# Will this change to a Trainium2 kernel pass its check?

The kernel runs 3 model parts in a row (persimmon, moonl, qwen317) on the 8 cores of one Trainium2 chip. It is written with Tile and Bass and kept as a source tree under src/, which a build step joins into one file. The check builds it, runs it in the instruction-level simulator with the race detector on, and compares the outputs with a reference. The source before the change passes.

## The change

~~~diff
--- a/src/common/attend.py
+++ b/src/common/attend.py
@@ -53,10 +53,10 @@
             yield self.output(self.late_banks)
     def scores(self, u):
         job, pe = self.job, self.job.pe
-        u.banks = self.score_banks.next()
-        u.pair = u.banks[0].pair
+        banks = self.score_banks.next()
+        u.pair, u.banks = banks[0].pair, banks if u.keys > 512 else banks[:1]
         job.touch(u.pair, job.mem.table16, *self.view.operands[0])
-        hold(pe, u.banks[0].free, u.banks[1].free, *self.view.score_marks(u.tile))
+        hold(pe, *(b.free for b in u.banks), *self.view.score_marks(u.tile))
         for start in range(0, u.keys, 512):
             stop = min(start + 512, u.keys)
             terms = self.view.score_terms(u.head, u.tile, slice(start, stop))
@@ -74,7 +74,8 @@
         maxed = job.V.tick(job.dve.tensor_reduce(top, s, AX.X, Op.max, negate=True))
         hold(job.act, maxed, u.probs.free)
         u.exped = job.A.tick(job.act.activation(u.p, s, Act.Exp, bias=top, accum_out=u.total))
-        u.banks[0].free = u.banks[1].free = u.exped
+        for bank in u.banks:
+            bank.free = u.exped
     def flip(self, u):
         job, dve, pe = self.job, self.job.dve, self.job.pe
         hold(dve, u.exped)
--- a/src/persimmon/norm_in.py
+++ b/src/persimmon/norm_in.py
@@ -22,7 +22,7 @@
     return job.V.tick(dve.tensor_scalar(out[:], x[:], mean, scale, Op.subtract, Op.mult))
 def flip_half(job, half, normed, banks):
     m = job.mem
-    src, out = getattr(m, f"normed{half}"), getattr(m, f"flipped{half}")
+    src, out = getattr(m, f"normed{half}"), getattr(m, f"firstT{half}")
     job.touch(src, m.norm_cols)
     hold(job.dve, job.norm_cols_ready)
     hold(job.act, job.norm_cols_ready)
--- a/src/persimmon/opening.py
+++ b/src/persimmon/opening.py
@@ -38,31 +38,34 @@
         marks = norm_in.arrange(self.job, half)
         if half:
             plan.load_weights(self.job, marks[-2:])
-            plan.load_bias_rows(self.job)
         self.flipped.update(dict.fromkeys(range(3 * half, 3 * half + 3), marks))
     def banks(self, t):
-        return (self.mem.banks[7], self.mem.banks[6]) if t == 5 else (self.mem.banks[t % 3], self.mem.banks[3 + t % 3])
+        return (self.mem.banks[t], self.mem.banks[3 + t]) if t < 3 else (self.mem.banks[1], self.mem.banks[3])
     def all(self, t):
         self.full[t] = project(self.job, t, self.flipped[t], *self.banks(t))
+    def quarter(self, t, i):
+        self.full[t] = project(self.job, t, self.flipped[t], *self.banks(t), range(4 * i, 4 * i + 4))
     def begin(self, t):
         self.sets[t] = self.rotation.begin(t, self.full[t], *self.banks(t))
     def finish(self, t):
         self.rotation.finish(self.sets[t])
     def flip(self, t, bank):
         self.rotation.flip(t, self.sets[t], self.mem.banks[bank])
-    def projections(self, tiles, vectors):
-        for t in tiles:
-            self.all(t)
-            if t == 0:
-                self.spread(vectors)
-            if t == 1:
-                self.arrange(1)
-            self.begin(t)
-            if t:
-                self.finish(t - 1)
-            if t > 1:
-                self.flip(t - 2, 6 + t % 2)
-    def close(self, bank):
-        tables.columns(self.job, self.mem.banks[bank])
-        self.job.result([self.mem.hT], [self.sets[5].flipped])
+    def projections(self, vectors):
+        self.arrange(0)
+        self.all(0)
+        self.spread(vectors)
+        self.begin(0)
+        self.all(1)
+        self.arrange(1)
+        self.begin(1)
+        self.finish(0)
+        self.all(2)
+        self.begin(2)
+        self.finish(1)
+        self.flip(0, 7)
+        tables.columns(self.job, self.mem.banks[6])
+    def close(self):
+        plan.load_bias_rows(self.job, [self.sets[5].summed, self.sets[5].ready])
+        self.job.result([self.mem.hT], [self.full[5]])
 
--- a/src/persimmon/plan.py
+++ b/src/persimmon/plan.py
@@ -30,15 +30,15 @@
         put(f"squares{i}", (128, 8, 64), F32, 164864 + 2048 * i, (0, 0))
         put(f"crossed{i}", (128, 8, 32), F32, 168960 + 1024 * i, (0, 0))
         put(f"qkr{i}", (128, 512), BF16, 171008 + 1024 * i, (0, 0))
-        put(f"qk_sums{i}", (128, 16), F32, 192256 + 64 * i, (0, 0))
-    put("turn_a", (128, 6, 2, 64), F32, 186112, (0, 0))
-    put("turn_b", (128, 6, 2, 32), F32, 189184, (0, 0))
+        put(f"qk_sums{i}", (128, 16), F32, 180288 + 64 * i, (0, 1))
+    put("turn_a", (128, 6, 2, 64), F32, 206432, (0.5, 0.5))
+    put("turn_b", (128, 6, 2, 32), F32, 193536, (0.5, 0.5))
     put("angles", (128, 2, 6, 16), BF16, 177792, (0, 0))
     put("head_gain", (128, 2, 64), F32, 183744, (0, 0))
     put("small_rows", (1, 896), BF16, 184256, (0, 0))
     put("norm_cols16", (128, 2, 16), BF16, 179968, (0, 0))
     put("norm_cols", (128, 2, 16), F32, 180032, (0, 0))
-    put("qkv_bias", (128, 768), BF16, 190720, (0, 0))
+    put("qkv_bias", (128, 768), BF16, 195072, (0.5, 0.5))
     put("normed0", (48, 2048), BF16, 147456, (0, 0))
     put("normed1", (48, 2048), BF16, 173056, (0, 0))
     put("table32", (128, 560), F32, 181248, (0, 0))
@@ -50,15 +50,17 @@
     attend.place(mem, "p_", 173056, (1, 2))
     for i in range(3):
         put(f"send{i}", (128, 2048), BF16, 181248 + 4096 * i, (1, 10))
-    put("flipped0", (128, 16, 48), BF16, 193536, (0, 4))
-    put("flipped1", (128, 16, 48), BF16, 195072, (0, 4))
+    put("firstT0", (128, 16, 48), BF16, 193536, (0, 0))
+    put("firstT1", (128, 16, 48), BF16, 195072, (0, 0))
+    put("flipped0", (128, 16, 48), BF16, 193536, (1, 4))
+    put("flipped1", (128, 16, 48), BF16, 195072, (1, 4))
     put("rows0", (48, 2048), BF16, 196608, (0, 11))
     put("rows1", (48, 2048), BF16, 200704, (0, 11))
     for t, at in enumerate((39936, 45056, 124160, 173056, 98304, 102400)):
         put(f"page{t}", (128, 2048), BF16, at, (9, 9))
     put("table16", (128, 560), BF16, 204800, (0, 11))
     put("vec_cols", (128, 128), F32, 205920, (0, 11))
-    put("bias_rows", (33, 2048), BF16, 206432, (0, 7))
+    put("bias_rows", (33, 2048), BF16, 206432, (1, 7))
     put("ones", (33, 128), BF16, 211776, (0, 7))
     put("room", (128, 32), F32, 210528, (0, 11))
     put("room2", (128, 32), F32, 210656, (0, 11))
@@ -96,10 +98,10 @@
     rows, first = getattr(job.mem, f"rows{half}"), job.rank if batch.engine is job.sp else job.rank_on_act
     row = first * 16 + 128 * (3 * half + j)
     batch.load(rows[16 * j : 16 * j + 16, :], job.ins["persimmon_x"][bass.ds(row, 16), :])
-def load_bias_rows(job):
+def load_bias_rows(job, after):
     job.touch(job.mem.bias_rows)
     job.bias_row_marks = []
     for row, n in ((0, "b_o"), (32, "b_down")):
         b = job.ins[f"persimmon_{n}"].rearrange("(o c) -> o c", o=1)
-        job.bias_row_marks.append(job.stream.load(job.mem.bias_rows[row : row + 1, :], b))
+        job.bias_row_marks.append(job.stream.load(job.mem.bias_rows[row : row + 1, :], b, after))
 
--- a/src/persimmon/program.py
+++ b/src/persimmon/program.py
@@ -2,38 +2,49 @@
 from src.persimmon import attention, middle, mlp
 from src.persimmon.opening import Opening
 def opening(job, vectors, projected):
-    m, x = job.mem, job.exchange
+    m, x, waiting = job.mem, job.exchange, []
+    def step():
+        done = next(steps)
+        if done:
+            job.result([done[1]], done[2])
+            waiting.append(done[:2])
     with x.block([m.first0[:], m.first1[:]], sends=2):
         with job.section():
             first = Opening(job)
             first.norm(0)
-        x.gather(m.first0[:], m.flipped0[:])
+        x.gather(m.first0[:], m.firstT0[:])
         with job.section():
             first.norm(1)
-        x.gather(m.first1[:], m.flipped1[:])
+        x.gather(m.first1[:], m.firstT1[:])
     with job.section():
-        first.arrange(0)
-        first.projections(range(5), vectors)
+        first.projections(vectors)
         steps = attention.begin(job).tiles(range(6), job.send_rows)
         advance(steps, 2)
-        first.all(5)
+        for t in (3, 4, 5):
+            for i in range(4):
+                first.quarter(t, i)
+                step()
+                if i == 0:
+                    first.flip(t - 2, 7)
+                if i == 1:
+                    first.finish(t - 1)
+            first.begin(t)
         projected(first.full[5])
-        first.begin(5)
-        advance(steps, 1)
-        first.finish(4)
-        first.flip(3, 7)
-        advance(steps, 2)
+        step()
         first.flip(4, 7)
-        advance(steps, 1)
+        step()
         first.finish(5)
-        advance(steps, 2)
+        step()
+        step()
         first.flip(5, 7)
-        first.close(7)
-    return first.own, steps
-def attention_and_up(job, own, steps, raised):
+        first.close()
+    return first.own, steps, waiting
+def attention_and_up(job, own, steps, waiting, raised):
     m, x = job.mem, job.exchange
     received = m.numbered("recv", range(6))
-    for t in range(6):
+    for t, rows in waiting:
+        x.scatter(received[t][:], rows[:])
+    for t in range(len(waiting), 6):
         if t == 4:
             with job.section():
                 advance(steps, 1)
--- a/src/persimmon/qkv.py
+++ b/src/persimmon/qkv.py
@@ -1,10 +1,11 @@
 from src.common.order import hold
 from src.persimmon.config import BLOCKS, COLS
-def project(job, t, flipped, qk_bank, v_bank):
+def project(job, t, flipped, qk_bank, v_bank, blocks=range(BLOCKS)):
     m, pe = job.mem, job.pe
     job.touch(m.hT, m.wqkv, qk_bank.pair, v_bank.pair)
-    hold(pe, qk_bank.free, v_bank.free)
-    for k in range(BLOCKS):
+    if blocks.start == 0:
+        hold(pe, qk_bank.free, v_bank.free)
+    for k in blocks:
         hold(pe, flipped[k])
         if k % 8 == 0:
             hold(pe, *job.wqkv_marks[k // 8])
--- a/src/schedule.py
+++ b/src/schedule.py
@@ -17,9 +17,9 @@
         moonl_plan.load_gate_up(job, [mark])
         moonl_plan.load_attention(job, [mark])
     with job.tc.manual_schedule():
-        own, steps = persimmon_program.opening(job, VECTORS, lambda mark: moonl_plan.load_projections(job, [mark]))
+        opened = persimmon_program.opening(job, VECTORS, lambda mark: moonl_plan.load_projections(job, [mark]))
         with job.exchange.block([t[:] for t in buffers], sends=35):
-            persimmon_program.attention_and_up(job, own, steps, raised)
+            persimmon_program.attention_and_up(job, *opened, raised)
             units, steps, projected = handover.down_and_entry(job, TILES)
             moonl_program.attention_and_middle(job, TILES, steps, ending.cover(job))
             ending.run(job, projected, units.read)
~~~

## Review

The diff moves turn_a, turn_b, qkv_bias and qk_sums in src/persimmon/plan.py, adds firstT tiles on the flipped tiles' bytes and gives load_bias_rows an after argument. From the memory plan of that file: which tiles share bytes 193536 to 211776 with the moved tiles, and what do the phase pairs beside each offset say?

~~~text
$ cat -n src/persimmon/plan.py | sed -n '1,80p'
1	import concourse.bass as bass
2	from src.common import attend
3	from src.common.arena import BF16, F32
4	EIGHT = ("core_a", "core_b", "hbm")
5	SHARDS = {
6	    **{f"persimmon_w_{n}": (None, EIGHT) for n in ("q", "k", "v", "up")},
7	    **{f"persimmon_b_{n}": (EIGHT,) for n in ("q", "k", "v", "up")},
8	    **{f"persimmon_w_{n}": (EIGHT, None) for n in ("o", "down")},
9	}
10	VECTORS = [f"persimmon_{n}" for n in ("g_m", "b_m", "b_up")]
11	def place(mem):
12	    put = mem.place
13	    put("first0", (128, 8, 16, 48), BF16, 0, (0, 0))
14	    put("first1", (128, 8, 16, 48), BF16, 12288, (0, 0))
15	    put("gathered0", (128, 8, 16, 48), BF16, 24576, (1, 4))
16	    put("gathered1", (128, 8, 16, 48), BF16, 36864, (1, 4))
17	    put("hT", (128, 16, 768), BF16, 24576, (0, 0))
18	    for i in range(6):
19	        put(f"recv{i}", (128, 2048), BF16, 4096 * i, (1, 11))
20	    put("wqkv", (128, 3, 16, 256), BF16, 49152, (0, 0))
21	    put("wup", (128, 16, 1024), BF16, 73728, (0, 4))
22	    put("wdn", (128, 8, 2048), BF16, 106496, (0, 6))
23	    put("wo", (128, 2, 2048), BF16, 139264, (0, 2))
24	    put("qkT", (128, 4, 768), BF16, 147456, (1, 2))
25	    put("v", (128, 6, 256), BF16, 153600, (0, 2))
26	    put("hidT", (128, 8, 6, 128), BF16, 139264, (3, 6))
27	    for i in range(2):
28	        put(f"qk{i}", (128, 8, 64), F32, 156672 + 2048 * i, (0, 0))
29	        put(f"turned{i}", (128, 8, 64), F32, 160768 + 2048 * i, (0, 0))
30	        put(f"squares{i}", (128, 8, 64), F32, 164864 + 2048 * i, (0, 0))
31	        put(f"crossed{i}", (128, 8, 32), F32, 168960 + 1024 * i, (0, 0))
32	        put(f"qkr{i}", (128, 512), BF16, 171008 + 1024 * i, (0, 0))
33	        put(f"qk_sums{i}", (128, 16), F32, 192256 + 64 * i, (0, 0))
34	    put("turn_a", (128, 6, 2, 64), F32, 186112, (0, 0))
35	    put("turn_b", (128, 6, 2, 32), F32, 189184, (0, 0))
36	    put("angles", (128, 2, 6, 16), BF16, 177792, (0, 0))
37	    put("head_gain", (128, 2, 64), F32, 183744, (0, 0))
38	    put("small_rows", (1, 896), BF16, 184256, (0, 0))
39	    put("norm_cols16", (128, 2, 16), BF16, 179968, (0, 0))
40	    put("norm_cols", (128, 2, 16), F32, 180032, (0, 0))
41	    put("qkv_bias", (128, 768), BF16, 190720, (0, 0))
42	    put("normed0", (48, 2048), BF16, 147456, (0, 0))
43	    put("normed1", (48, 2048), BF16, 173056, (0, 0))
44	    put("table32", (128, 560), F32, 181248, (0, 0))
45	    put("vec_rows", (128, 128), BF16, 183488, (0, 0))
46	    put("res0", (48, 2048), F32, 156672, (1, 5))
47	    put("res1", (48, 2048), F32, 164864, (1, 7))
48	    for i in range(2):
49	        put(f"relu{i}", (128, 384), F32, 151552 + 1536 * i, (3, 4))
50	    attend.place(mem, "p_", 173056, (1, 2))
51	    for i in range(3):
52	        put(f"send{i}", (128, 2048), BF16, 181248 + 4096 * i, (1, 10))
53	    put("flipped0", (128, 16, 48), BF16, 193536, (0, 4))
54	    put("flipped1", (128, 16, 48), BF16, 195072, (0, 4))
55	    put("rows0", (48, 2048), BF16, 196608, (0, 11))
56	    put("rows1", (48, 2048), BF16, 200704, (0, 11))
57	    for t, at in enumerate((39936, 45056, 124160, 173056, 98304, 102400)):
58	        put(f"page{t}", (128, 2048), BF16, at, (9, 9))
59	    put("table16", (128, 560), BF16, 204800, (0, 11))
60	    put("vec_cols", (128, 128), F32, 205920, (0, 11))
61	    put("bias_rows", (33, 2048), BF16, 206432, (0, 7))
62	    put("ones", (33, 128), BF16, 211776, (0, 7))
63	    put("room", (128, 32), F32, 210528, (0, 11))
64	    put("room2", (128, 32), F32, 210656, (0, 11))
65	    put("eps", (128, 2), F32, 210784, (0, 11))
66	def load_inputs(job):
67	    m, ins, load = job.mem, job.ins, job.stream.load
68	    job.touch(m.wqkv, m.norm_cols16)
69	    cols = ((j, ins[f"persimmon_{n}"].rearrange("(p k) -> p k", k=16)) for j, n in enumerate(("g_a", "b_a")))
70	    job.norm_cols_marks = [load(m.norm_cols16[:, j, :], src) for j, src in cols]
71	    job.wqkv_marks = [[], []]
72	    for part in range(2):
73	        for j, n in enumerate("qkv"):
74	            w = ins[f"persimmon_w_{n}"].rearrange("(p k) c -> p k c", k=16)
75	            ks = slice(8 * part, 8 * part + 8)
76	            job.wqkv_marks[part].append(load(m.wqkv[:, j, ks, :], w[:, ks, :]))
77	def load_rows(job, batch, angles):
78	    m, ins, at = job.mem, job.ins, 0
79	    job.touch(m.small_rows, m.angles)
80	    for n in ("b_q", "b_k", "b_v", "g_qn", "g_kn"):
~~~

Plan lines 13 to 63 show offsets with phase pairs; by the diff turn_b would take firstT0's bytes from 193536, qkv_bias firstT1's from 195072, and turn_a those of bias_rows from 206432. Hazards: a turn_b or qkv_bias write before the gather has read firstT, and bias_rows loaded over a live turn_a. Following put from plan line 12, what does the arena that the file imports do with the phases and with tiles that share bytes?

~~~text
$ cat -n src/common/arena.py | sed -n '1,70p'
1	from concourse import mybir
2	from src.common.order import Ring
3	F32, BF16 = mybir.dt.float32, mybir.dt.bfloat16
4	SIZE = {F32: 4, BF16: 2}
5	BASE = 16512
6	BYTES = 212736
7	class Bank:
8	    def __init__(self, pair, half):
9	        self.pair = pair
10	        self.f32 = pair[:, 512 * half : 512 * half + 512]
11	        self.b16 = self.f32.bitcast(BF16)
12	        self.free = None
13	class Arena:
14	    def __init__(self, nc):
15	        self.nc, self.placed, self.mem = nc, [], {}
16	        self.slab = nc.alloc_sbuf_tensor("slab", [128, BYTES], mybir.dt.uint8)
17	        self.pairs = [nc.alloc_psum_tensor(f"pair{i}", [128, 1024], F32) for i in range(4)]
18	        self.banks = [Bank(self.pairs[i // 2], i % 2) for i in range(8)]
19	    def place(self, name, shape, dtype, at, phases):
20	        size = SIZE[dtype]
21	        for n in shape[1:]:
22	            size *= n
23	        assert at % 32 == 0 and at + size <= BYTES, (name, at, size)
24	        for other, lo, hi, first, last in self.placed:
25	            apart = at >= hi or lo >= at + size or phases[0] > last or first > phases[1]
26	            assert apart, f"{name} at {at}+{size} meets {other} at {lo}..{hi}"
27	        self.placed.append((name, at, at + size, *phases))
28	        self.mem[name] = self.nc.alloc_sbuf_tensor_at(name, list(shape), dtype, offset=BASE + at)
29	        return self.mem[name]
30	    def __getattr__(self, name):
31	        return self.__dict__["mem"][name]
32	    def numbered(self, name, numbers):
33	        return [self.mem[f"{name}{i}"] for i in numbers]
34	    def ring(self, *numbers):
35	        return Ring(self.banks[i] for i in numbers)
~~~

Arena lines 24 to 26 assert that tiles sharing bytes have disjoint phases, and order nothing at run time; firstT, the half phase and bias_rows pass on their pairs. Plan line 50 places p_ tiles from 173056 in phases 1 to 2, so qk_sums at 180288 (new phases 0 to 1) could meet them. From src/common/attend.py in the diff: where do the p_ tiles end, and which banks and waits does scores use with one bank for short units?

~~~text
$ cat -n src/common/attend.py | sed -n '1,80p'
1	from concourse import mybir
2	from src.common.arena import BF16, F32
3	from src.common.order import Ring, Slot, hold
4	from src.common.warm import keep
5	Op, Act = mybir.AluOpType, mybir.ActivationFunctionType
6	AX = mybir.AxisListType
7	def place(mem, prefix, at, phases):
8	    for i in range(2):
9	        mem.place(f"{prefix}probs{i}", (128, 768), BF16, at + 1536 * i, phases)
10	        mem.place(f"{prefix}probsT{i}", (128, 768), BF16, at + 3072 + 1536 * i, phases)
11	        mem.place(f"{prefix}mixT{i}", (128, 256), BF16, at + 6144 + 512 * i, phases)
12	    mem.place(f"{prefix}soft_room", (128, 8), F32, at + 7168, phases)
13	def advance(steps, n):
14	    for _ in range(n):
15	        assert next(steps) is None
16	def finish(steps):
17	    while (done := next(steps)) is None:
18	        pass
19	    return done
20	class Unit:
21	    def __init__(self, tile, head):
22	        self.tile, self.head, self.keys = tile, head, 128 * (tile + 1)
23	class Attention:
24	    def __init__(self, job, view):
25	        m = job.mem
26	        self.job, self.view = job, view
27	        self.score_banks = Ring([m.banks[0:2], m.banks[2:4]])
28	        self.flip_banks, self.mix_bank = m.ring(4, 5), m.banks[6]
29	        self.out_banks, self.late_banks = m.ring(7), m.ring(7, 0, 1, 2, 3)
30	        pair = lambda name: Ring([Slot(getattr(m, f"{view.prefix}{name}{i}")) for i in range(2)])
31	        self.probs, self.flips, self.mixes = pair("probs"), pair("probsT"), pair("mixT")
32	        self.room = getattr(m, f"{view.prefix}soft_room")
33	        self.rooms = Ring([self.room[:, 2 * i : 2 * i + 2] for i in range(4)])
34	        self.chunks, self.copies = [], []
35	    def tiles(self, tiles, send):
36	        units = [Unit(t, h) for t in tiles for h in range(self.view.heads)]
37	        n = len(units)
38	        for i in range(-2, n + 1):
39	            keep(self.job, self.out_banks.items[0], self.view.fillers.get(i, 0))
40	            if i + 2 < n:
41	                self.scores(units[i + 2])
42	            if 0 <= i + 1 < n:
43	                self.soften(units[i + 1])
44	            if 0 <= i < n:
45	                self.flip(units[i])
46	            if i >= 1:
47	                self.mix(units[i - 1])
48	            done = [self.output(self.out_banks) for _ in range(min(self.view.chunks_a_step, len(self.chunks)))]
49	            if i >= 1 and units[i - 1].head == self.view.heads - 1:
50	                self.collect(units[i - 1], send(units[i - 1].tile))
51	            yield done[-1] if done else None
52	        while self.chunks:
53	            yield self.output(self.late_banks)
54	    def scores(self, u):
55	        job, pe = self.job, self.job.pe
56	        u.banks = self.score_banks.next()
57	        u.pair = u.banks[0].pair
58	        job.touch(u.pair, job.mem.table16, *self.view.operands[0])
59	        hold(pe, u.banks[0].free, u.banks[1].free, *self.view.score_marks(u.tile))
60	        for start in range(0, u.keys, 512):
61	            stop = min(start + 512, u.keys)
62	            terms = self.view.score_terms(u.head, u.tile, slice(start, stop))
63	            for j, (q, k) in enumerate(terms):
64	                ends = stop < u.keys and j == len(terms) - 1
65	                pe.matmul(u.pair[:, start:stop], q, k, start=j == 0, stop=ends)
66	        u.scored = job.P.tick(pe.matmul(u.pair[:, u.keys - 128 : u.keys], job.ident, job.causal, start=False, stop=True))
67	    def soften(self, u):
68	        job = self.job
69	        u.probs, room = self.probs.next(), self.rooms.next()
70	        top, u.total = room[:, 0:1], room[:, 1:2]
71	        job.touch(u.pair, self.room, u.probs.t)
72	        u.p, s = u.probs.t[:, : u.keys], u.pair[:, : u.keys]
73	        hold(job.dve, u.scored)
74	        maxed = job.V.tick(job.dve.tensor_reduce(top, s, AX.X, Op.max, negate=True))
75	        hold(job.act, maxed, u.probs.free)
76	        u.exped = job.A.tick(job.act.activation(u.p, s, Act.Exp, bias=top, accum_out=u.total))
77	        u.banks[0].free = u.banks[1].free = u.exped
78	    def flip(self, u):
79	        job, dve, pe = self.job, self.job.dve, self.job.pe
80	        hold(dve, u.exped)
~~~

The p_ tiles end at 173056+7168+32=180256, below qk_sums at 180288, so the placement assert holds there. Attend lines 27 to 29 give score banks 0 to 3, flip banks 4 and 5, mix bank 6 and out bank 7, which the opening also uses in the diff. Continuing in the same file: do flip, mix and output wait on bank.free, and what does output return to the diff's step()?

~~~text
$ cat -n src/common/attend.py | sed -n '78,150p'
78	    def flip(self, u):
79	        job, dve, pe = self.job, self.job.dve, self.job.pe
80	        hold(dve, u.exped)
81	        inverted = job.V.tick(dve.reciprocal(u.total, u.total))
82	        hold(dve, inverted)
83	        ready = job.V.tick(dve.tensor_scalar(u.p, u.p, u.total, None, Op.mult))
84	        u.bank = self.flip_banks.next()
85	        job.touch(u.bank.pair, self.room, u.probs.t, job.mem.table16)
86	        hold(pe, ready, u.bank.free)
87	        for k in range(u.tile + 1):
88	            cut = slice(128 * k, 128 * k + 128)
89	            last = pe.transpose(u.bank.b16[:, cut], u.p[:, cut], job.ident)
90	        u.probs.free = u.turned = job.P.tick(last)
91	    def mix(self, u):
92	        job, pe, view = self.job, self.job.pe, self.view
93	        u.flips = self.flips.next()
94	        job.touch(u.flips.t, self.mix_bank.pair, u.bank.pair, *view.operands[1])
95	        hold(job.dve, u.turned, u.flips.free)
96	        u.bank.free = job.V.tick(job.dve.tensor_copy(u.flips.t[:, : u.keys], u.bank.b16[:, : u.keys]))
97	        hold(pe, u.bank.free, *view.value_marks(u.tile))
98	        if u.head == 0:
99	            hold(pe, self.mix_bank.free)
100	        rows, cols = view.mix_place(u.head)
101	        for k in range(u.tile + 1):
102	            flipped = u.flips.t[:, 128 * k : 128 * k + 128]
103	            last = pe.matmul(self.mix_bank.f32[rows, cols], view.values(u.head, k), flipped, start=k == 0, stop=k == u.tile)
104	        u.flips.free = u.mixed = job.P.tick(last)
105	    def collect(self, u, out):
106	        job, slot = self.job, self.mixes.next()
107	        job.touch(slot.t, self.mix_bank.pair)
108	        hold(job.act, u.mixed, slot.free)
109	        self.mix_bank.free = job.A.tick(job.act.activation(slot.t[:], self.mix_bank.f32[:, :256], Act.Copy))
110	        self.chunks = [(u.tile, slot, self.mix_bank.free, out, n) for n in range(self.view.chunks)]
111	    def output(self, banks):
112	        job, pe, view = self.job, self.job.pe, self.view
113	        tile, slot, mixed, out, n = self.chunks.pop(0)
114	        bank, cut = banks.next(), slice(512 * n, 512 * n + 512)
115	        job.touch(bank.pair, slot.t, out, *view.operands[2])
116	        hold(pe, mixed, bank.free, *view.out_marks)
117	        for k in range(2):
118	            last = pe.matmul(bank.f32, slot.t[:, 128 * k : 128 * k + 128], view.out_weights(k, cut), start=k == 0, stop=k == 1)
119	        slot.free = self.read = job.P.tick(last)
120	        if banks is self.late_banks and n % 2:
121	            hold(job.dve, slot.free)
122	            bank.free = job.V.tick(job.dve.tensor_copy(out[:, cut], bank.f32))
123	        else:
124	            hold(job.act, slot.free)
125	            bank.free = job.A.tick(job.act.activation(out[:, cut], bank.f32, Act.Copy))
126	        self.copies.append(bank.free)
127	        if n == view.chunks - 1:
128	            copies, self.copies = self.copies, []
129	            return tile, out, copies
~~~

The diff's opening calls self.rotation.begin on banks 0 to 5 for tiles 0 to 2 and on banks 1 and 3 for tiles 3 to 5, calls flip on bank 7, and reads sets[5].summed and sets[5].ready for the bias_rows load. Where over src/ are turn_a, turn_b, qkv_bias, bias_rows, qk_sums, head_gain, small_rows and the rotation's summed and ready marks written and read?

~~~text
$ grep -rnE 'turn_a|turn_b|qkv_bias|bias_row|qk_sums|head_gain|small_rows|\.summed|\.ready|rotat' src
src/ending.py:18:                copies, _ = mlp.down(job, t, out, banks, gate_up.ready)
src/moonl/mlp.py:34:        self.ready = slot.free
src/persimmon/tail.py:8:    job.touch(res, m.ones, m.bias_rows)
src/persimmon/tail.py:9:    hold(job.pe, job.bias_row_marks[1], job.ones_ready)
src/persimmon/tail.py:10:    bias = m.ones[32:33, :], m.bias_rows[32:33, :]
src/persimmon/opening.py:5:from src.persimmon.rotate import Rotation, spread_rows
src/persimmon/opening.py:6:from src.persimmon.rotate import tables as turn_tables
src/persimmon/opening.py:24:        self.rotation, self.sets, self.full, self.flipped = Rotation(job), {}, {}, {}
src/persimmon/opening.py:41:            plan.load_bias_rows(self.job)
src/persimmon/opening.py:48:        self.sets[t] = self.rotation.begin(t, self.full[t], *self.banks(t))
src/persimmon/opening.py:50:        self.rotation.finish(self.sets[t])
src/persimmon/opening.py:52:        self.rotation.flip(t, self.sets[t], self.mem.banks[bank])
src/persimmon/mlp.py:33:        self.ready = slot.free
src/persimmon/plan.py:33:        put(f"qk_sums{i}", (128, 16), F32, 192256 + 64 * i, (0, 0))
src/persimmon/plan.py:34:    put("turn_a", (128, 6, 2, 64), F32, 186112, (0, 0))
src/persimmon/plan.py:35:    put("turn_b", (128, 6, 2, 32), F32, 189184, (0, 0))
src/persimmon/plan.py:37:    put("head_gain", (128, 2, 64), F32, 183744, (0, 0))
src/persimmon/plan.py:38:    put("small_rows", (1, 896), BF16, 184256, (0, 0))
src/persimmon/plan.py:41:    put("qkv_bias", (128, 768), BF16, 190720, (0, 0))
src/persimmon/plan.py:61:    put("bias_rows", (33, 2048), BF16, 206432, (0, 7))
src/persimmon/plan.py:79:    job.touch(m.small_rows, m.angles)
src/persimmon/plan.py:82:        batch.load(m.small_rows[:, at : at + src.shape[1]], src)
src/persimmon/plan.py:99:def load_bias_rows(job):
src/persimmon/plan.py:100:    job.touch(job.mem.bias_rows)
src/persimmon/plan.py:101:    job.bias_row_marks = []
src/persimmon/plan.py:104:        job.bias_row_marks.append(job.stream.load(job.mem.bias_rows[row : row + 1, :], b))
src/persimmon/middle.py:14:    job.touch(res, rows, m.room2, m.ones, m.bias_rows)
src/persimmon/middle.py:15:    hold(job.pe, job.bias_row_marks[0], job.ones_ready)
src/persimmon/middle.py:17:    bias = m.ones[0:1, :], m.bias_rows[0:1, :]
src/persimmon/program.py:59:    job.up_ready = up.ready
src/persimmon/rotate.py:10:    job.touch(m.ones, m.small_rows, m.qkv_bias, m.head_gain, *(b.pair for b in banks))
src/persimmon/rotate.py:13:    pe.matmul(banks[0].f32, m.ones[:1, :], m.small_rows[:, :512], start=True, stop=True)
src/persimmon/rotate.py:14:    full = job.P.tick(pe.matmul(banks[1].f32[:, :384], m.ones[:1, :], m.small_rows[:, 512:], start=True, stop=True))
src/persimmon/rotate.py:16:    banks[0].free = job.V.tick(job.dve.tensor_copy(m.qkv_bias[:, :512], banks[0].f32))
src/persimmon/rotate.py:18:    job.act.activation(m.qkv_bias[:, 512:], banks[1].f32[:, :256], Act.Copy)
src/persimmon/rotate.py:19:    gains = m.head_gain[:].rearrange("p j e -> p (j e)")
src/persimmon/rotate.py:25:    job.touch(m.turn_a, m.turn_b, m.angles, m.head_gain)
src/persimmon/rotate.py:29:        every = lambda cut: m.head_gain[:, j, cut].unsqueeze(1).broadcast_to([128, TILES, cut.stop - cut.start])
src/persimmon/rotate.py:32:            pool.tensor_tensor(m.turn_a[:, :, j, to], cos, every(to), Op.mult)
src/persimmon/rotate.py:33:            last = G.tick(pool.tensor_tensor(m.turn_b[:, :, j, to], sin, every(other), Op.mult))
(56 lines in all)
~~~

Attend lines 86, 99 (for head 0) and 116 hold a bank's free in flip, mix and output, and output returns tile, out and copies at line 129 after the last chunk. The grep, cut at 40 lines, shows writers in src/persimmon/rotate.py: qkv_bias at lines 16 and 18, turn_a and turn_b at 32 and 33. Which engines write these, after which waits, and what does begin hold, tick and set as summed?

~~~text
$ cat -n src/persimmon/rotate.py | sed -n '1,80p'
1	from concourse import mybir
2	from src.common.norms import inverse_root
3	from src.common.order import Ring, hold
4	from src.persimmon.config import EPS, HEAD, SCALE, TILES, TURN
5	Op, Act = mybir.AluOpType, mybir.ActivationFunctionType
6	AX = mybir.AxisListType
7	PARTS = ((slice(0, TURN), slice(TURN, 2 * TURN), -1.0), (slice(TURN, 2 * TURN), slice(0, TURN), 1.0))
8	def spread_rows(job, landed, angles_landed, banks):
9	    m, pe = job.mem, job.pe
10	    job.touch(m.ones, m.small_rows, m.qkv_bias, m.head_gain, *(b.pair for b in banks))
11	    job.ones_ready = job.V.tick(job.dve.memset(m.ones[:], 1.0))
12	    hold(pe, job.ones_ready, landed)
13	    pe.matmul(banks[0].f32, m.ones[:1, :], m.small_rows[:, :512], start=True, stop=True)
14	    full = job.P.tick(pe.matmul(banks[1].f32[:, :384], m.ones[:1, :], m.small_rows[:, 512:], start=True, stop=True))
15	    hold(job.dve, full)
16	    banks[0].free = job.V.tick(job.dve.tensor_copy(m.qkv_bias[:, :512], banks[0].f32))
17	    hold(job.act, full)
18	    job.act.activation(m.qkv_bias[:, 512:], banks[1].f32[:, :256], Act.Copy)
19	    gains = m.head_gain[:].rearrange("p j e -> p (j e)")
20	    banks[1].free = job.A.tick(job.act.activation(gains, banks[1].f32[:, 256:384], Act.Copy))
21	    job.spread_marks = [banks[0].free, banks[1].free]
22	    job.angles_landed = angles_landed
23	def tables(job):
24	    m, pool, G = job.mem, job.pool, job.G
25	    job.touch(m.turn_a, m.turn_b, m.angles, m.head_gain)
26	    hold(pool, *job.spread_marks, job.angles_landed)
27	    cos, sin = m.angles[:, 0], m.angles[:, 1]
28	    for j, scale in ((0, SCALE), (1, 1.0)):
29	        every = lambda cut: m.head_gain[:, j, cut].unsqueeze(1).broadcast_to([128, TILES, cut.stop - cut.start])
30	        rest = slice(2 * TURN, HEAD)
31	        for to, other, sign in PARTS:
32	            pool.tensor_tensor(m.turn_a[:, :, j, to], cos, every(to), Op.mult)
33	            last = G.tick(pool.tensor_tensor(m.turn_b[:, :, j, to], sin, every(other), Op.mult))
34	            hold(pool, last)
35	            last = G.tick(pool.tensor_scalar(m.turn_b[:, :, j, to], m.turn_b[:, :, j, to], sign * scale, None, Op.mult))
36	        last = G.tick(pool.tensor_copy(m.turn_a[:, :, j, rest], every(rest)))
37	        if scale != 1.0:
38	            hold(pool, last)
39	            last = G.tick(pool.tensor_scalar(m.turn_a[:, :, j, :], m.turn_a[:, :, j, :], scale, None, Op.mult))
40	    job.turn_ready = last
41	class Scratch:
42	    def __init__(self, m, i):
43	        self.qk, self.turned, self.squares = (getattr(m, f"{n}{i}") for n in ("qk", "turned", "squares"))
44	        self.crossed, self.qkr, self.sums = (getattr(m, f"{n}{i}") for n in ("crossed", "qkr", "qk_sums"))
45	        self.squared = self.reduced = self.summed = self.flipped = self.ready = None
46	class Rotation:
47	    def __init__(self, job):
48	        self.job, self.sets = job, Ring([Scratch(job.mem, i) for i in range(2)])
49	    def begin(self, t, full, qk_bank, v_bank):
50	        job, m, s = self.job, self.job.mem, self.sets.next()
51	        dve, act, pool = job.dve, job.act, job.pool
52	        job.touch(m.qkv_bias, m.v, m.turn_a, m.turn_b, qk_bank.pair, v_bank.pair)
53	        job.touch(s.qk, s.turned, s.squares, s.crossed)
54	        hold(dve, full, s.squared, s.summed, *job.spread_marks)
55	        flat = s.qk[:].rearrange("p h e -> p (h e)")
56	        qk = qk_bank.free = job.V.tick(dve.tensor_tensor(flat, qk_bank.f32, m.qkv_bias[:, :512], Op.add))
57	        hold(act, qk, s.reduced)
58	        s.squared = job.A.tick(act.activation(s.squares[:], s.qk[:], Act.Square))
59	        v_bank.free = job.V.tick(dve.tensor_tensor(m.v[:, t, :], v_bank.f32[:, :256], m.qkv_bias[:, 512:], Op.add))
60	        job.v_marks[t] = v_bank.free
61	        four = lambda ap: ap.rearrange("p (j h) e -> p j h e", j=2)
62	        spread = lambda ap: ap.unsqueeze(2).broadcast_to([128, 2, 4, ap.shape[-1]])
63	        hold(pool, qk, job.turn_ready, s.ready)
64	        turned = job.G.tick(pool.tensor_tensor(four(s.turned[:]), four(s.qk[:]), spread(m.turn_a[:, t]), Op.mult))
65	        for to, other, _ in PARTS:
66	            crossed = four(s.crossed[:, :, to])
67	            last = job.G.tick(pool.tensor_tensor(crossed, four(s.qk[:, :, other]), spread(m.turn_b[:, t, :, to]), Op.mult))
68	        hold(pool, turned, last)
69	        both = s.turned[:, :, : 2 * TURN]
70	        s.summed = job.G.tick(pool.tensor_tensor(both, both, s.crossed[:], Op.add))
71	        return s
72	    def finish(self, s):
73	        job, dve = self.job, self.job.dve
74	        sums, scale = s.sums[:, :8], s.sums[:, 8:]
75	        job.touch(s.sums, s.qkr, s.squares, s.turned)
76	        hold(dve, s.squared)
77	        s.reduced = job.V.tick(dve.tensor_reduce(sums, s.squares[:], AX.X, Op.add))
78	        ready = inverse_root(job, scale, sums, 1.0 / HEAD, EPS, s.reduced)
79	        hold(dve, ready, s.summed, s.flipped)
80	        out = s.qkr[:].rearrange("p (h e) -> p h e", h=8)
~~~

Rotate lines 16 and 18 write qkv_bias on DVE and ACT after full, line 26 lets Pool write the turn tables after spread_marks, and lines 54 and 63 hold begin. finish is open past line 80. Hazard: qkv_bias and turn_b writes while firstT0 or firstT1 is still being gathered. From the diff's Opening: when do spread, arrange and tables run?

~~~text
$ cat -n src/persimmon/opening.py | sed -n '1,68p'
1	from src.common import norms, tables
2	from src.common.stream import Batch
3	from src.persimmon import norm_in, plan
4	from src.persimmon.qkv import project
5	from src.persimmon.rotate import Rotation, spread_rows
6	from src.persimmon.rotate import tables as turn_tables
7	class Opening:
8	    def __init__(self, job):
9	        m = self.mem = job.mem
10	        self.job = job
11	        job.touch(m.rows0, m.rows1)
12	        batches = [Batch(job, engine, f"own_rows{half}") for half, engine in enumerate((job.sp, job.act))]
13	        for j in range(3):
14	            for half, batch in enumerate(batches):
15	                plan.load_own_rows(job, half, j, batch)
16	        self.own = [[b.landed()] for b in batches]
17	        plan.load_inputs(job)
18	        tables.load(job)
19	        self.rows, self.angles = Batch(job, job.act, "rows_landed"), Batch(job, job.act, "angles_landed")
20	        plan.load_rows(job, self.rows, self.angles)
21	        job.act.preload_act_table_set("natural_log_exp_and_others")
22	        norms.constants(job)
23	        job.v_marks, job.qkT_marks = [None] * 6, [None] * 6
24	        self.rotation, self.sets, self.full, self.flipped = Rotation(job), {}, {}, {}
25	    def norm(self, half):
26	        job, m = self.job, self.mem
27	        normed = norm_in.norm_half(job, half, self.own[half])
28	        if not half:
29	            tables.cast(job)
30	            norm_in.columns(job)
31	        job.pe_ready = job.tables_ready
32	        norm_in.flip_half(job, half, normed, m.banks[4:6] if half else m.banks[6:8])
33	    def spread(self, vectors):
34	        tables.vectors(self.job, vectors)
35	        spread_rows(self.job, self.rows.landed(), self.angles.landed(), self.mem.banks[6:8])
36	        turn_tables(self.job)
37	    def arrange(self, half):
38	        marks = norm_in.arrange(self.job, half)
39	        if half:
40	            plan.load_weights(self.job, marks[-2:])
41	            plan.load_bias_rows(self.job)
42	        self.flipped.update(dict.fromkeys(range(3 * half, 3 * half + 3), marks))
43	    def banks(self, t):
44	        return (self.mem.banks[7], self.mem.banks[6]) if t == 5 else (self.mem.banks[t % 3], self.mem.banks[3 + t % 3])
45	    def all(self, t):
46	        self.full[t] = project(self.job, t, self.flipped[t], *self.banks(t))
47	    def begin(self, t):
48	        self.sets[t] = self.rotation.begin(t, self.full[t], *self.banks(t))
49	    def finish(self, t):
50	        self.rotation.finish(self.sets[t])
51	    def flip(self, t, bank):
52	        self.rotation.flip(t, self.sets[t], self.mem.banks[bank])
53	    def projections(self, tiles, vectors):
54	        for t in tiles:
55	            self.all(t)
56	            if t == 0:
57	                self.spread(vectors)
58	            if t == 1:
59	                self.arrange(1)
60	            self.begin(t)
61	            if t:
62	                self.finish(t - 1)
63	            if t > 1:
64	                self.flip(t - 2, 6 + t % 2)
65	    def close(self, bank):
66	        tables.columns(self.job, self.mem.banks[bank])
67	        self.job.result([self.mem.hT], [self.sets[5].flipped])
~~~

The waits of the gathered tiles must be traced: the diff sends firstT0 and firstT1 through x.gather and loads bias_rows through job.stream.load with after. Which lines over src/ define gather, scatter, block, result, section, touch, load, hold and tick, with what arguments?

~~~text
$ grep -rnE 'def (gather|scatter|block|result|section|touch|load|hold|tick|send_rows|arrange|columns|wait|manual_schedule|spread)\b|job\.result\(|\.landed' src
src/ending.py:19:                job.result([out], copies)
src/ending.py:26:        job.result([m.tokens1], [gated])
src/ending.py:38:        job.result([m.tokens0], [gated])
src/handover.py:23:            job.result([out], copies)
src/handover.py:41:        job.result([out], [*first, *rest])
src/handover.py:50:        job.result([m.tokens0], [asked])
src/handover.py:70:        job.result([m.tokens1], [asked])
src/qwen317/enter.py:27:    job.result([stacked], [read])
src/qwen317/finish.py:36:    job.result([m.y3], copies)
src/qwen317/finish.py:46:    job.result([m.y2, received], [bank.free, read])
src/qwen317/attend.py:7:def spread(job, dst, src):
src/moonl/tail.py:12:    job.result([out, *received], [*marks, read])
src/moonl/project.py:31:    def columns(self, half, weights, blocks, source):
src/moonl/project.py:75:    def arrange(self, half):
src/moonl/project.py:85:        job.result([latent], [self.moved])
src/moonl/enter.py:23:    job.result([out], marks)
src/moonl/enter.py:61:    job.result([out], [flip_bank.free])
src/moonl/middle.py:12:    job.result(received, [read])
src/moonl/program.py:9:            job.result([rows], copies)
src/common/stream.py:6:    def load(self, dst, src, after=()):
src/common/stream.py:17:    def load(self, dst, src):
src/common/tables.py:9:def load(job):
src/common/tables.py:18:    job.table_landed = batch.landed()
src/common/tables.py:40:    job.vec_first, job.vec_count, job.vec_landed = first, at, batch.landed()
src/common/tables.py:41:def columns(job, bank):
src/common/order.py:8:    def tick(self, inst):
src/common/order.py:12:def hold(engine, *marks):
src/common/exchange.py:10:    def block(self, buffers, sends):
src/common/exchange.py:19:    def scatter(self, dst, src):
src/common/exchange.py:21:    def gather(self, dst, src):
src/common/job.py:19:    def section(self):
src/common/job.py:27:    def send_rows(self, tile):
src/common/job.py:29:    def touch(self, *tensors):
src/common/job.py:34:    def result(self, tensors, marks):
src/persimmon/norm_in.py:9:def columns(job):
src/persimmon/norm_in.py:32:    job.result([out], marks)
src/persimmon/norm_in.py:33:def arrange(job, half):
src/persimmon/norm_in.py:44:    job.result([src], [marks[-1], marks[-2]])
src/persimmon/tail.py:13:    job.result([rows, *received], [*marks, read])
src/persimmon/opening.py:16:        self.own = [[b.landed()] for b in batches]
(49 lines in all)
~~~

Opening lines 33 to 36 hand the rows and angles marks and banks 6 and 7 to spread_rows and then build the turn tables, and arrange calls into src/persimmon/norm_in.py, not yet read. The grep puts section, touch and result in src/common/job.py lines 19 to 34. What is a section wrapped in, and what do touch and result register?

~~~text
$ cat -n src/common/job.py | sed -n '1,60p'
1	from contextlib import contextmanager
2	from src.common.arena import Arena
3	from src.common.exchange import Exchange
4	from src.common.order import Clock, hold
5	from src.common.stream import Stream
6	class Job:
7	    def __init__(self, tc, ins, outs):
8	        self.tc, self.nc, self.ins, self.outs = tc, tc.nc, ins, outs
9	        nc = tc.nc
10	        self.pe, self.dve, self.act, self.pool, self.sp = nc.tensor, nc.vector, nc.scalar, nc.gpsimd, nc.sync
11	        self.P, self.V, self.A, self.G = (Clock(tc, f"{n}_count") for n in ("pe", "dve", "act", "pool"))
12	        self.mem = Arena(nc)
13	        self.early, self.late = tc.alloc_semaphore("section_open"), tc.alloc_semaphore("section_result")
14	        self.stream = Stream(self, depth=12)
15	        self.exchange = Exchange(self)
16	        self.rank, self.rank_on_act = self.sp.partition_id(), self.act.partition_id()
17	        self.done, self.results = None, []
18	    @contextmanager
19	    def section(self):
20	        self.done, self.results = {(self.early, 1): [], (self.late, 1): []}, []
21	        with self.tc.tile_critical(done=self.done):
22	            self.pe.nop().then_inc(self.early, 1)
23	            yield
24	            hold(self.pool, *self.results)
25	            self.pool.nop().then_inc(self.late, 1)
26	        self.done = None
27	    def send_rows(self, tile):
28	        return getattr(self.mem, f"send{tile % 3}")
29	    def touch(self, *tensors):
30	        listed = self.done[self.early, 1]
31	        for t in tensors:
32	            if all(t.name != x.name for x in listed):
33	                listed.append(t[:])
34	    def result(self, tensors, marks):
35	        self.done[self.late, 1] += [t[:] for t in tensors]
36	        self.results += marks
~~~

Job lines 19 to 36 wrap a section in tile_critical: touch lists tensors under section_open, and result lists them under section_result, which Pool increments after holding the results' marks. Those lines do not show what a section waits for at entry. Open hazard: qkv_bias and turn_b are written while firstT1 or firstT0 is still sent. The grep puts the diff's x.gather in src/common/exchange.py: does that file show what marks the local source as read, or a wait at the block's end?

~~~text
$ cat -n src/common/exchange.py | sed -n '1,60p'
1	from contextlib import contextmanager
2	from concourse import mybir
3	from concourse.replica_groups import get_cc_xor_peer_info
4	CORES = 8
5	ALL = [list(range(CORES))]
6	class Exchange:
7	    def __init__(self, job):
8	        self.job, self.call, self.used = job, None, 0
9	    @contextmanager
10	    def block(self, buffers, sends):
11	        with self.job.tc.collective(replica_groups=ALL, sems=sends, shared_outs=buffers) as self.call:
12	            self.used = 0
13	            yield
14	    def send(self, dst, src, **pattern):
15	        sem = self.call.sems[self.used]
16	        self.used += 1
17	        count = self.call.remote_dma_broadcast_einops(dst, src, remote_sem=sem, **pattern)
18	        self.call.wait_inc(sem, count, acquire=[dst])
19	    def scatter(self, dst, src):
20	        self.send(dst, src, rearrange="R (S i) n -> S (R i) n")
21	    def gather(self, dst, src):
22	        self.send(dst, src, repeat="R p k i -> S p R k i")
23	    def stack_rows(self, dst, src):
24	        self.send(dst, src, repeat="R p n -> S (R p) n")
25	    def to_first(self, pages):
26	        sem = self.call.sems[self.used]
27	        self.used += 1
28	        for arm in self.job.tc.SwitchCoreId([mybir.EngineType.Pool], n=128):
29	            rank = arm.logical % CORES
30	            first = arm.logical - rank
31	            if rank:
32	                peer = get_cc_xor_peer_info(arm.logical, rank)
33	                to = dict(pid=peer.peer_pid, routing_id=peer.peer_routing_id, dma_engine_mask=peer.peer_dma_mask)
34	                for page, rows in pages:
35	                    self.call.remote_dma(page[16 * rank : 16 * rank + 16, :], rows, remote_sem=sem, **to)
36	            else:
37	                masks = [get_cc_xor_peer_info(first + r, r).peer_dma_mask for r in range(1, CORES)]
38	                count = len(pages) * sum(m.bit_count() for m in masks)
39	                self.call.wait_inc(sem, count, acquire=[page[:] for page, _ in pages])
40	    def store(self, out, pages, tiles):
41	        for t, (page, rows) in zip(tiles, pages):
42	            self.job.sp.dma_start(out[128 * t : 128 * t + 16, :], rows)
43	            self.job.sp.dma_start(out[128 * t + 16 : 128 * t + 128, :], page[16:, :])
~~~

Exchange lines 14 to 18 send on a call's semaphore and let wait_inc acquire dst; they show no release of the source and no wait at the block's end, so the qkv_bias and turn_b hazard stays open. The diff also renames flip_half's output and adds after to the bias_rows load. Who else calls flip_half or uses flipped0 and flipped1, where is Scratch.ready set, and which line in stream.py holds after?

~~~text
$ grep -rnE 'flip_half|flipped\{|m\.flipped|"flipped|s\.ready|\*after|after\)|def columns|vec_cols|turn_ready' src
src/qwen317/plan.py:40:def load_keys(job, parts, after):
src/qwen317/plan.py:45:        job.kcache_marks[i] = job.stream.load(m.kcache[:, 4 * i : 4 * i + 4, :], src[:, 4 * i : 4 * i + 4], after)
src/qwen317/plan.py:46:def load_values(job, after):
src/qwen317/plan.py:50:    job.vcache_marks = [job.stream.load(m.vcache[:, 4 * i : 4 * i + 4], src[:, 4 * i : 4 * i + 4], after) for i in range(4)]
src/qwen317/plan.py:51:def load_weights(job, after):
src/qwen317/plan.py:57:        job.wqkv3_marks.append(load(m.wqkv3[:, :, at : at + width], w, after))
src/qwen317/plan.py:59:    job.wo3_mark = load(m.wo3[:], wo, after)
src/qwen317/plan.py:60:def load_small(job, after):
src/qwen317/plan.py:66:        job.small3_marks.append(load(m.gain3[:, j, :], g, after))
src/qwen317/plan.py:68:        job.small3_marks.append(load(m.angles3[:, j, :], ins[f"qwen317_{n}"].broadcast_to([32, 64]), after))
src/qwen317/plan.py:70:    job.small3_marks.append(load(m.pick[:], pick[:, :], after))
src/qwen317/enter.py:31:    job.touch(m.h3, m.h3T, m.table16, m.vec_cols, bank.pair)
src/qwen317/enter.py:37:    gain = m.vec_cols[:, at : at + BLOCKS].unsqueeze(2).broadcast_to([128, BLOCKS, n])
src/qwen317/prepare.py:37:def clear(job, after):
src/qwen317/prepare.py:40:    hold(pool, *after)
src/moonl/project.py:15:def turn_tables(job, bank, after):
src/moonl/project.py:22:        hold(act, job.P.tick(last), *after)
src/moonl/project.py:31:    def columns(self, half, weights, blocks, source):
src/moonl/plan.py:60:def load_projections(job, after):
src/moonl/plan.py:65:    job.wkv_mark = load(m.wkv[:], by_block("w_kv"), after)
src/moonl/plan.py:70:            job.wq2_marks.append(load(m.wq2[:, :, at : at + width], src, after))
src/moonl/plan.py:71:    job.wlift_mark = load(m.wlift[:], by_block("w_lift")[:, :, bass.ds(odd * 256, 512)], after)
src/moonl/plan.py:82:def load_attention(job, after):
src/moonl/plan.py:86:    job.wo2_mark = job.stream.load(m.wo2[:], wo, after)
src/moonl/plan.py:87:def load_gate_up(job, after):
src/moonl/plan.py:95:            job.wgu_marks.append(load(m.wgu[:, ks, 512 * j : 512 * j + 512], w[:, ks, :], after))
src/moonl/plan.py:96:def load_down(job, part, after):
src/moonl/plan.py:100:    job.wdn2_marks[part] = job.stream.load(m.wdn2[:, ks, :], w[:, ks, :], after)
src/moonl/enter.py:20:    job.touch(normed, m.vec_cols)
src/moonl/enter.py:51:    job.touch(lat, m.table16, m.vec_cols, flip_bank.pair)
src/common/stream.py:10:        hold(sp, *after)
src/common/tables.py:41:def columns(job, bank):
src/common/tables.py:43:    job.touch(m.vec_rows, m.vec_cols, bank.pair)
src/common/tables.py:47:    bank.free = job.cols_ready = job.V.tick(job.dve.tensor_copy(m.vec_cols[:, :n], bank.b16[:, :n]))
src/common/tables.py:50:    return job.mem.vec_cols[:, at : at + 1]
src/persimmon/norm_in.py:9:def columns(job):
src/persimmon/norm_in.py:23:def flip_half(job, half, normed, banks):
src/persimmon/norm_in.py:25:    src, out = getattr(m, f"normed{half}"), getattr(m, f"flipped{half}")
src/persimmon/opening.py:32:        norm_in.flip_half(job, half, normed, m.banks[4:6] if half else m.banks[6:8])
src/persimmon/mlp.py:15:        job.touch(m.wup, m.hidT, m.vec_cols)
(59 lines in all)
~~~

The src listing has one call of flip_half, opening.py line 32, and stream.py line 10 holds the load on after; it was cut at 40 of 59 lines, so the users of flipped0 and Scratch.ready stay open. Job line 21 wraps spread in tile_critical, which decides the firstT hazard: what do the docs say a critical section waits for at entry, and are overlapping addresses matched under different tensor names?

~~~text
$ grep -rnE 'tile_critical|critical section|[Oo]verlap.*(tensor|address|bytes|alias)|source.*(released|release|reuse)|wait_inc' docs
(library or docs, not printed)
~~~

The output of the docs grep is not printed, so for the section that Job line 21 opens with done= the firstT hazard stays open. Still unread: the end of finish, most of norm_in.py, flipped0's users and the later loop of program.py. Will the changed kernel pass?

## Verdict

1. The change runs attention steps between projection quarters, moves rotation tables and loads bias_rows late.
2. Placement: arena.py 24-26 needs disjoint bytes or phases. The p_ tiles end at 173056+7168+32=180256, below qk_sums at 180288. turn_a ends at 206432+3072=209504, below room at 210528; its phase 0.5 precedes bias_rows' phase 1. turn_b and qkv_bias lie after firstT0 and firstT1.
3. bias_rows over turn_a: sets[5] is the last Scratch begun. rotate.py 64-70 reads turn_a, holds turned, then ticks summed; Pool is held in order by these marks. stream.py 10 holds the loads on after. Closed.
4. Score banks: attend.py 60-66 writes at most 512 columns for tiles 0 to 3, so one bank; bank 1 and bank 3 serve the projections. Longer units wait on the frees of both their banks; for tiles 3 to 5 rotate.py 56 and 59 set those of banks 1 and 3, and soften sets the other. Closed.
5. hT is released at full[5], the last projection's mark; likely sufficient, since qkv.py was seen only in the diff.
6. Heaviest risk: spread writes qkv_bias and turn_b on bytes the gathers send. exchange.py shows no source release; Tile's alias ordering at section edges likely covers it. Open, weighed as small.
7. Also open: the end of rotation's finish, flipped0's later users, and the loop at t == 4 after the waiting rows. Each likely keeps its order. No failing line was found.

Forecast: passes.

## The check

~~~text
tile_stack_persimmon_moonl_qwen317.py: 43 modules, 1893 lines
Relative error of output 0 in the simulator: 3.856e-03
Relative error of output 1 in the simulator: 5.331e-03
Relative error of output 2 in the simulator: 5.075e-03
1 passed
~~~

## What the pass rests on

The check printed 1 passed, so the forecast held. The choice on which safety may rest most is the pair of marks that close() hands to load_bias_rows, since bias_rows takes turn_a's bytes; the earlier grep shows stream.py line 10 holding after. Without those marks, which other waits in load would still stand before the bias_rows DMA, and on which engine?

~~~text
$ cat -n src/common/stream.py | sed -n '1,40p'
1	from src.common.order import Mark, hold
2	class Stream:
3	    def __init__(self, job, depth):
4	        self.job, self.depth, self.count = job, depth, 0
5	        self.sems = [job.tc.alloc_semaphore(f"load{i}") for i in range(depth)]
6	    def load(self, dst, src, after=()):
7	        sp, lap, sem = self.job.sp, self.count // self.depth, self.sems[self.count % self.depth]
8	        if lap:
9	            sp.wait_ge(sem, 16 * lap)
10	        hold(sp, *after)
11	        sp.dma_start(dst, src).then_inc(sem, 16)
12	        self.count += 1
13	        return Mark(sem, 16 * lap + 16)
14	class Batch:
15	    def __init__(self, job, engine, name):
16	        self.engine, self.sem, self.count = engine, job.tc.alloc_semaphore(name), 0
17	    def load(self, dst, src):
18	        self.engine.dma_start(dst, src).then_inc(self.sem, 16)
19	        self.count += 1
20	    def landed(self):
21	        return Mark(self.sem, 16 * self.count)
~~~

stream.py lines 8 to 11 put two waits on SP before a DMA: a lap wait on an earlier load of the same semaphore, and hold on after. Neither the lap wait nor full[5], which the diff hands to load_projections, is a mark of Pool's read of turn_a for tile 5 at rotate.py line 64. Does the run fail when close() passes no marks, and through which check?

The marks summed and ready of sets[5] in close() guard turn_a, whose bytes from 206432 to 209504 bias_rows now shares. Pool reads turn_a[:, 5] at rotate.py line 64 and ticks summed at line 70; the bias_rows DMA on SP waits for that through stream.py line 10. Without the marks SP waits for the lap of its semaphore and what it already waited for, so the DMA writes rows 0 and 32 while Pool may still read turn_a there. No wait orders that write after the last read.

~~~diff
--- a/src/persimmon/opening.py
+++ b/src/persimmon/opening.py
@@ -66,6 +66,6 @@
         self.flip(0, 7)
         tables.columns(self.job, self.mem.banks[6])
     def close(self):
-        plan.load_bias_rows(self.job, [self.sets[5].summed, self.sets[5].ready])
+        plan.load_bias_rows(self.job, [])
         self.job.result([self.mem.hT], [self.full[5]])
 
~~~

Data race: the race detector likely raises RaceCondition between the bias_rows DMA on SP's queue and Pool's read of turn_a in begin.

~~~text
tile_stack_persimmon_moonl_qwen317.py: 43 modules, 1893 lines
E   concourse.bass_interp.WorkerRaceCondition: Worker process crashed during simulation: 1 (exit code 1), 2 (exit code 1), 3 (exit code 1), 4 (exit code 1), 5 (exit code 1), 6 (exit code 1), 7 (exit code 1), 8 (exit code 1)
E   Worker 1 raised bass_rust.RaceCondition: Single-core race (core 0)
E   WRITE(timed_kernel/bias_rows_168) without proper synchronization with prior op READ(timed_kernel/turn_a_128) which is Pool instruction #41, but this WRITE is only synchronized with Pool instructions through #40. The current op is SDMA packets on HWDGE queue of SP (qSPDynamicHW) engines 0 (#40 on engine 0).
E   Prior Instruction I-1411 :  PL TensorTensor wait:S[dve_count]>=83 out=[dt.float32@timed_kernel/turned1_123_set:[[512, 128], [1, 512]]] in=[dt.float32@timed_kernel/qk1_122_set:[[512, 128], [1, 512]], dt.float32@timed_kernel/turn_a_128_set+640:[[768, 128], [64, 2], [0, 4], [1, 64]]] op=AluOpType.mult  update:S[pool_count]++1 layer=timed_kernel
E   Current Instruction I-1665 :  SP DMACopy wait:S[load1]>=48 out=[dt.bfloat16@timed_kernel/bias_rows_168_set:[[2048, 1], [1, 2048]]] in=[dt.bfloat16@persimmon_b_o_set:[[2048, 1], [1, 2048]]] queue=qSPDynamicHW mode=Copy oob_is_err=True cce_op=AluOpType.bypass single_packet=False ant_dge_precooked=True  update:S[load1]+=16 layer=timed_kernel
E   Prior READ AP: PhysicalAccessPattern(ap=[[768, 128], [64, 2], [0, 4], [1, 64]], offset=640, dtype=dt.float32, dynamic_ap_info=None, memref='timed_kernel/turn_a_128', memsetref='timed_kernel/turn_a_128_set', shape_register=None, bass_ap=None)
E   Current WRITE AP: PhysicalAccessPattern(ap=[[2048, 1], [1, 2048]], offset=0, dtype=dt.bfloat16, dynamic_ap_info=None, memref='timed_kernel/bias_rows_168', memsetref='timed_kernel/bias_rows_168_set', shape_register=None, bass_ap=None)
E   Shadow view of prior READ:635
E   Shadow view of current WRITE:716
E   Prior Instruction Traceback:
E     File "test_sim_stack_persimmon_moonl_qwen317.py", line 1161, in test_tile_stack_persimmon_moonl_qwen317
E       _rtest()
E     File "test_sim_stack_persimmon_moonl_qwen317.py", line 867, in test_tile_stack_persimmon_moonl_qwen317
E       _ret = tile_stack_persimmon_moonl_qwen317_kernel(tc, ins, outs)
E     File "src/main.py:9, in tile_stack_persimmon_moonl_qwen317_kernel
E       schedule__run(common_job__Job(tc, ins, outs))
E     File "src/schedule.py:20, in schedule__run
E       opened = persimmon_program__opening(job, schedule__VECTORS, lambda mark: moonl_plan__load_projections(job, [mark]))
E     File "src/persimmon/program.py:31, in persimmon_program__opening
E       first.begin(t)
E     File "src/persimmon/opening.py:49, in begin
E       self.sets[t] = self.rotation.begin(t, self.full[t], *self.banks(t))
E     File "src/persimmon/rotate.py:64, in begin
E       turned = job.G.tick(pool.tensor_tensor(four(s.turned[:]), four(s.qk[:]), spread(m.turn_a[:, t]), persimmon_rotate__Op.mult))
E   Current Instruction Traceback:
E     File "test_sim_stack_persimmon_moonl_qwen317.py", line 1161, in test_tile_stack_persimmon_moonl_qwen317
E       _rtest()
E     File "test_sim_stack_persimmon_moonl_qwen317.py", line 867, in test_tile_stack_persimmon_moonl_qwen317
E       _ret = tile_stack_persimmon_moonl_qwen317_kernel(tc, ins, outs)
E     File "src/main.py:9, in tile_stack_persimmon_moonl_qwen317_kernel
E       schedule__run(common_job__Job(tc, ins, outs))
E     File "src/schedule.py:20, in schedule__run
E       opened = persimmon_program__opening(job, schedule__VECTORS, lambda mark: moonl_plan__load_projections(job, [mark]))
E     File "src/persimmon/program.py:40, in persimmon_program__opening
E       first.close()
E     File "src/persimmon/opening.py:69, in close
E       persimmon_plan__load_bias_rows(self.job, [])
E     File "src/persimmon/plan.py:106, in persimmon_plan__load_bias_rows
E       job.bias_row_marks.append(job.stream.load(job.mem.bias_rows[row : row + 1, :], b, after))
E     File "src/common/stream.py:11, in load
E       sp.dma_start(dst, src).then_inc(sem, 16)
E   caused by RuntimeError: in instruction I-1665: OpDebugInfo(OpDebugInfoData { op_name: None, tensorizer_id: None, filename: Some("tile_stack_persimmon_moonl_qwen317.py"), lineno: Some(119), bass_funcname: Some("common_stream__Stream.load"), kernel_name: Some("test_tile_stack_persimmon_moonl_qwen317:timed_kernel"), 
E   (The other workers' errors are in this exception's `raised`, and on stderr.)
1 failed
~~~

## Why

In the changed src/persimmon/plan.py, bias_rows and turn_a both start at 206432; their phases satisfy Arena.place's assert, which adds no wait at run time. Opening.close passes sets[5].summed and sets[5].ready to load_bias_rows, and stream.py line 10 makes SP hold them before the DMA. With both marks the kernel passed; without them worker 1 raised RaceCondition: the bias_rows write was not ordered after Pool's read of turn_a at rotate.py line 64. Both marks were removed together, so the runs do not show whether one suffices, nor do they isolate what orders qkv_bias and turn_b after the sends of firstT1 and firstT0. To carry away: while bias_rows and turn_a lay on separate bytes, loading bias_rows with no marks passed; once they shared bytes, the late load raced without the marks and passed with both.

Read before the verdict: src/persimmon/plan.py:1-80, src/common/arena.py:1-70, src/common/attend.py:1-80, src/common/attend.py:78-150, src/persimmon/rotate.py:1-80, src/persimmon/opening.py:1-68, src/common/job.py:1-60, src/common/exchange.py:1-60.
